# Will this change to a Trainium2 kernel pass its check?

The kernel runs 3 model parts in a row (fastc, vitl, phimoe) on the 8 cores of one Trainium2 chip. It is written with Tile and Bass and kept as a source tree under src/, which a build step joins into one file. The check builds it, runs it in the instruction-level simulator with the race detector on, and compares the outputs with a reference. The source before the change passes.

## The change

~~~diff
--- a/src/common/exchange.py
+++ b/src/common/exchange.py
@@ -14,20 +14,31 @@
     def gather(self, m, *moves):
         sems = [next(self.sems) for _ in moves]
         for arm in m.tc.SwitchCoreId([mybir.EngineType.Pool], n=128):
-            chip, rank = arm.logical // 8 * 8, arm.logical % 8
-            peers = [get_cc_xor_peer_info(chip + r, r) for r in range(1, 8)]
+            rank = arm.logical % 8
             if not rank:
                 self.cc.wait_entry_barrier(synchronizes=[out for out, _ in moves])
             for sem, (out, src) in zip(sems, moves):
                 if rank:
-                    to = peers[rank - 1]
-                    self.cc.remote_dma(out[:, rank, :], src, remote_sem=sem, pid=to.peer_pid, routing_id=to.peer_routing_id, dma_engine_mask=to.peer_dma_mask)
+                    self.cc.remote_dma(out[:, rank, :], src, remote_sem=sem, **route(arm, 0))
                 else:
-                    self.cc.wait_inc(sem, sum(p.peer_dma_mask.bit_count() for p in peers), acquire=[out])
+                    inc = sum(route(arm, r)["dma_engine_mask"].bit_count() for r in range(1, 8))
+                    self.cc.wait_inc(sem, inc, acquire=[out])
+    def from_core(self, m, rank, out, src):
+        sem = next(self.sems)
+        for arm in m.tc.SwitchCoreId([mybir.EngineType.Pool], n=128):
+            if arm.logical % 8 == rank:
+                for r in (0, 1, 2, 3, 4, 5, 6, 7):
+                    self.cc.remote_dma(out, src, remote_sem=sem, **route(arm, r))
+            else:
+                self.cc.wait_entry_barrier(synchronizes=[out])
+            self.cc.wait_inc(sem, route(arm, rank)["dma_engine_mask"].bit_count(), acquire=[out])
 @contextmanager
 def opened(m, outs, sends, stream=None):
     with m.tc.collective(replica_groups=EVERYONE, shared_outs=outs, sems=sends, stream=stream) as cc:
         yield Opened(cc)
+def route(arm, rank):
+    to = get_cc_xor_peer_info(arm.logical, arm.logical % 8 ^ rank)
+    return dict(pid=to.peer_pid, routing_id=to.peer_routing_id, dma_engine_mask=to.peer_dma_mask)
 def on_core_0(m, engine):
     for arm in m.tc.SwitchCoreId([engine], n=128):
         if arm.logical % 8 == 0:
--- a/src/phimoe/state.py
+++ b/src/phimoe/state.py
@@ -15,7 +15,7 @@
         self.flag = at("ph_flag", [128, 1], F32)
         self.avg = at("ph_avg", [128, 128], BF16)
         self.last_send = at("ph_last_send", [128, 8, ROWS], BF16)
-        self.last_got = at("ph_last_got", [128, 8, 8 * ROWS], BF16)
+        self.last_got = at("ph_last_got", [128, 8, ROWS], BF16)
         self.last_hid = at("ph_last_hid", [128, 4, ROWS], BF16)
         self.last_x = at("ph_last_x", [128, 8 * ROWS], F32)
         self.share = at("ph_share", [128, 8 * ROWS], BF16)
--- a/src/schedule.py
+++ b/src/schedule.py
@@ -31,15 +31,15 @@
     with opened(m, [f.V[:, :, 0:64]], 3, "values") as cc:
         values(m, f)
         cc.send(*values_to_heads(f))
-    stream.start(4, 5, 6, behind=(f.kT, f.V))
+    stream.start(4, 5, 6, 7, behind=(f.kT, f.V))
     with opened(m, [f.mix_got[0:84, :, :]], 1) as cc:
         fc_attend.attend(m, f)
         cc.send(fc_attend.to_owners(f))
     load_small(m, f, v, h)
-    stream.start(7, 8, 9, behind=(f.mix_got,))
+    stream.start(8, 9, behind=(f.mix_got,))
     with opened(m, [c[:, :, :, :] for c in v.c_all], 2) as cc:
         conv(m, f)
-        stream.start(10, 11)
+        stream.start(10)
         ffn(m, f, f.x, "f2", f.f2up, f.f2down, Fold(m, v), then_out(m, f), 5, now=(0,))
         turn_out(m, f, 0)
         cc.send(to_next(f, v, 0))
@@ -50,9 +50,9 @@
 def vitl(m, f, v, h, stream, y0_all):
     turn_bias(m, v)
     enter(m, v)
-    stream.start(12, 13, behind=v.c_all)
+    stream.start(11, 12, behind=v.c_all)
     aside(m, (), *to_rows(f, y0_all))
-    stream.start(14)
+    stream.start(13, 14)
     v.load_late(m, y0_all)
     with opened(m, [v.mix_got[:, :, :]], 1) as cc:
         vl_attend.attend(m, v)
@@ -63,7 +63,7 @@
     own = Own(m, v)
     with opened(m, [h.last_got[:, :, :]], 1) as cc:
         project(m, v, h)
-        cc.send(last_to_all(h))
+        last_to_all(m, h, cc)
     with opened(m, [h.shares[:, :, :]], 1) as cc:
         last_mlp(m, v, h, own)
         cc.send(shares_to_all(h))
--- a/src/vitl/last.py
+++ b/src/vitl/last.py
@@ -4,14 +4,13 @@
 from src.vitl.config import SLOPE
 def last_mlp(m, v, h, own):
     nc, pe, act, dve, rows = m.nc, m.pe, m.act, m.dve, slice(LAST, LAST + ROWS)
-    got = h.last_got[:, 7, :].rearrange("p (k t) -> p k t", t=ROWS)
     with section(m, "vl_last") as done:
         own.begin(done)
         own.up(8)
         ps = [m.arena.bank(6)[:, ROWS * j : ROWS * j + ROWS] for j in range(4)]
         for j in range(4):
             for k in range(8):
-                last = nc.tensor.matmul(ps[j], lhsT=v.up[0][:, k, 128 * j : 128 * j + 128], rhs=got[:, k, :], start=k == 0, stop=k == 7)
+                last = nc.tensor.matmul(ps[j], lhsT=v.up[0][:, k, 128 * j : 128 * j + 128], rhs=h.last_got[:, k, :], start=k == 0, stop=k == 7)
         act.wait(pe.did(last))
         for j in range(4):
             hid = act.did(nc.scalar.activation(out=h.last_hid[:, j, :], in_=ps[j], func=ACT.Silu, scale=SLOPE, bias=v.b_up[:, j : j + 1]))
--- a/src/vitl/project.py
+++ b/src/vitl/project.py
@@ -1,6 +1,5 @@
 from src.common.consts import add_row
 from src.common.engines import section
-from src.common.exchange import to_all
 from src.common.names import ALU
 from src.common.norms import Turner, in_turn
 from src.common.warm import keep_warm
@@ -47,6 +46,6 @@
         done.act = [v.mixT, v.cols.cols]
         done.dve = [v.mixT, v.cols.cols, v.xb, v.b_down, *s.own(), *s.xn, m.arena.pairs[2]]
         done.pool = [s.rstd, s.mv, m.const.half]
-def last_to_all(h):
-    return to_all(h.last_got[:, :, :], h.last_send[:, :, :].rearrange("p k t -> p (k t)"), "R p f -> S p R f")
+def last_to_all(m, h, cc):
+    cc.from_core(m, 7, h.last_got[:, :, :], h.last_send[:, :, :])
 
~~~

## Review

The diff makes last_to_all call a new method from_core in src/common/exchange.py and rewrites gather around a helper route. What do Opened, its semaphores, send and the wait after a send look like in that file before the change?

~~~text
$ cat -n src/common/exchange.py | sed -n '1,70p'
1	from contextlib import contextmanager
2	from concourse import mybir
3	from concourse.replica_groups import get_cc_xor_peer_info
4	from src.common.engines import whole
5	from src.common.names import EVERYONE
6	class Opened:
7	    def __init__(self, cc):
8	        self.cc, self.sems = cc, iter(cc.sems)
9	    def send(self, *moves):
10	        for out, src, kind, pattern, sizes in moves:
11	            sem = next(self.sems)
12	            inc = self.cc.remote_dma_broadcast_einops(out, src, remote_sem=sem, sizes=sizes, exact_deps=True, **{kind: pattern})
13	            self.cc.wait_inc(sem, inc, acquire=[out])
14	    def gather(self, m, *moves):
15	        sems = [next(self.sems) for _ in moves]
16	        for arm in m.tc.SwitchCoreId([mybir.EngineType.Pool], n=128):
17	            chip, rank = arm.logical // 8 * 8, arm.logical % 8
18	            peers = [get_cc_xor_peer_info(chip + r, r) for r in range(1, 8)]
19	            if not rank:
20	                self.cc.wait_entry_barrier(synchronizes=[out for out, _ in moves])
21	            for sem, (out, src) in zip(sems, moves):
22	                if rank:
23	                    to = peers[rank - 1]
24	                    self.cc.remote_dma(out[:, rank, :], src, remote_sem=sem, pid=to.peer_pid, routing_id=to.peer_routing_id, dma_engine_mask=to.peer_dma_mask)
25	                else:
26	                    self.cc.wait_inc(sem, sum(p.peer_dma_mask.bit_count() for p in peers), acquire=[out])
27	@contextmanager
28	def opened(m, outs, sends, stream=None):
29	    with m.tc.collective(replica_groups=EVERYONE, shared_outs=outs, sems=sends, stream=stream) as cc:
30	        yield Opened(cc)
31	def on_core_0(m, engine):
32	    for arm in m.tc.SwitchCoreId([engine], n=128):
33	        if arm.logical % 8 == 0:
34	            yield
35	def aside(m, behind, *moves):
36	    with opened(m, [out for out, *_ in moves], len(moves), "aside") as cc:
37	        if behind:
38	            m.nc.gpsimd.keepalive_nop([m.nc.gpsimd.lower_ap(whole(t)) for t in behind])
39	        cc.send(*moves)
40	def in_written_order(m):
41	    return m.tc.manual_schedule(engines={mybir.EngineType.Pool, mybir.EngineType.SP})
42	def to_all(out, src, pattern, **sizes):
43	    return out, src, "repeat", pattern, sizes or None
44	def swap(out, src, pattern, **sizes):
45	    return out, src, "rearrange", pattern, sizes or None
~~~

The file shows that send does one broadcast and one wait_inc per move, while gather calls remote_dma and wait_entry_barrier directly, as does the new from_core in the diff. Where does the library define those calls, the collective itself and get_cc_xor_peer_info?

~~~text
$ grep -rnE 'def (remote_dma|wait_entry_barrier|get_cc_xor_peer_info|collective|wait_inc|remote_dma_broadcast_einops|SwitchCoreId|_?entry_barrier)|peer_dma_mask|class .*Collective' lib/concourse
(library or docs, not printed)
~~~

The search pointed to replica_groups.py lines 536 and 551 for peer_dma_mask and get_cc_xor_peer_info, and to quad_alltoall.py line 747 for an overriding wait_inc; the definition of remote_dma was not in the part shown. Does get_cc_xor_peer_info in replica_groups.py accept an xor of 0, as route(arm, rank) gives for the core itself, and is the mask symmetric between two cores?

~~~text
$ cat -n lib/concourse/replica_groups.py | sed -n '528,605p'
(library or docs, not printed)
~~~

The search for definitions pointed to integration.py line 7088 for collective and to quad_alltoall.py line 736 for a subclass of TileCollectiveContext. At which lines of integration.py do the context, remote_dma, wait_inc and the entry barrier stand?

~~~text
$ grep -rnE 'class TileCollectiveContext|def .*(remote_dma|entry_barrier|wait_inc|exit|close|finish|_send|acquire|__enter__)|_entry_barrier_wait_once\(' lib/concourse/kernels/custom_comms/integration.py
(nothing)
~~~

replica_groups.py showed that an xor of 0 is not rejected by get_cc_xor_peer_info itself and that the mask comes from the ordered pair of cores; its symmetry was not shown. The integration.py search matched nothing, so that file did not show where the context and its barrier stand. The diff also moves stream.start groups: what stands around them in src/schedule.py, and in which order?

~~~text
$ cat -n src/schedule.py | sed -n '1,80p'
1	from src.common.exchange import aside, in_written_order, on_core_0, opened
2	from src.common.names import BF16, SP
3	from src.common.stream import Stream
4	from src.fastc import attend as fc_attend
5	from src.fastc.conv import conv
6	from src.fastc.config import EPS
7	from src.fastc.ffn import ffn, then_norm
8	from src.fastc.final import second_group, then_out, to_next, to_rows, turn_out
9	from src.fastc.qkv import queries_keys, to_heads, values, values_to_heads
10	from src.fastc.start import Meanwhile, load_small, start
11	from src.fastc.state import Fastc
12	from src.phimoe import attend as ph_attend
13	from src.phimoe.leave import leave, mix_to_all, y2_of_all
14	from src.phimoe.prepare import prepare
15	from src.phimoe.rows import shares_to_all
16	from src.phimoe.state import Phimoe
17	from src.vitl import attend as vl_attend
18	from src.vitl.config import PIECES
19	from src.vitl.enter import enter
20	from src.vitl.fold import Fold, fold_bias_now
21	from src.vitl.last import last_mlp
22	from src.vitl.mlp import Own, rest
23	from src.vitl.project import last_to_all, project, turn_bias
24	from src.vitl.state import Vitl
25	def fastc(m, f, v, h, stream):
26	    start(m, f, stream)
27	    ffn(m, f, f.xin, "f1", f.f1up, f.f1down, Meanwhile(m, f), then_norm(m, f, EPS), 3)
28	    with opened(m, [f.qT[0:64, :], f.kT[0:64, :]], 2) as cc:
29	        queries_keys(m, f)
30	        cc.send(*to_heads(f))
31	    with opened(m, [f.V[:, :, 0:64]], 3, "values") as cc:
32	        values(m, f)
33	        cc.send(*values_to_heads(f))
34	    stream.start(4, 5, 6, behind=(f.kT, f.V))
35	    with opened(m, [f.mix_got[0:84, :, :]], 1) as cc:
36	        fc_attend.attend(m, f)
37	        cc.send(fc_attend.to_owners(f))
38	    load_small(m, f, v, h)
39	    stream.start(7, 8, 9, behind=(f.mix_got,))
40	    with opened(m, [c[:, :, :, :] for c in v.c_all], 2) as cc:
41	        conv(m, f)
42	        stream.start(10, 11)
43	        ffn(m, f, f.x, "f2", f.f2up, f.f2down, Fold(m, v), then_out(m, f), 5, now=(0,))
44	        turn_out(m, f, 0)
45	        cc.send(to_next(f, v, 0))
46	        second_group(m, f)
47	        fold_bias_now(m, v)
48	        turn_out(m, f, 1)
49	        cc.send(to_next(f, v, 1))
50	def vitl(m, f, v, h, stream, y0_all):
51	    turn_bias(m, v)
52	    enter(m, v)
53	    stream.start(12, 13, behind=v.c_all)
54	    aside(m, (), *to_rows(f, y0_all))
55	    stream.start(14)
56	    v.load_late(m, y0_all)
57	    with opened(m, [v.mix_got[:, :, :]], 1) as cc:
58	        vl_attend.attend(m, v)
59	        cc.send(vl_attend.to_owners(v))
60	    m.nc.sync.dma_start(out=m.outs[0][:, :], in_=y0_all[:, :])
61	    prepare(m, h)
62	    stream.start(16, behind=(v.mix_got,))
63	    own = Own(m, v)
64	    with opened(m, [h.last_got[:, :, :]], 1) as cc:
65	        project(m, v, h)
66	        cc.send(last_to_all(h))
67	    with opened(m, [h.shares[:, :, :]], 1) as cc:
68	        last_mlp(m, v, h, own)
69	        cc.send(shares_to_all(h))
70	    stream.start(17, 15, 18, behind=(h.shares,))
71	    return own
72	def phimoe(m, v, h, own):
73	    store = m.nc.sync.dma_start
74	    rows = m.outs[1][:, :].rearrange("(r p) f -> p r f", p=128)
75	    def y1_out(i):
76	        cols = slice(PIECES[i][0], PIECES[i][0] + PIECES[i][1])
77	        store(out=rows[:, 0, cols], in_=v.y1[i][:, :])
78	        store(out=rows[:, 1:8, cols], in_=h.y1_all[i][:, 1:8, :])
79	    with opened(m, [h.mix_all[:, :, :]], 1) as cc:
80	        ph_attend.attend(m, h, own)
~~~

schedule.py lines 57 to 69 showed three collectives in a row, on v.mix_got, h.last_got and h.shares, with last_to_all inside the second. In which file of the library do wait_entry_barrier and remote_dma with a remote_sem stand, so that the barrier of a sending arm can be read?

~~~text
$ grep -rnE 'wait_entry_barrier|_entry_barrier_wait_once|def remote_dma\b|class TileCollectiveContext' lib/concourse
(library or docs, not printed)
~~~

The search pointed to tile.py: remote_dma at line 1108, wait_entry_barrier at line 1200, and _entry_barrier_wait_once at line 1416. What do remote_dma and wait_entry_barrier do there about the entry barrier?

~~~text
$ cat -n lib/concourse/tile.py | sed -n '1138,1217p'
(library or docs, not printed)
~~~

tile.py showed that a transfer carries the wait for the entry barrier if it is the collective's first operation in its basic block, and that wait_entry_barrier is for a core whose first operation there is no transfer; the lines did not show when a sender's source is free again. What does the class at line 603 say about the reuse of the source?

~~~text
$ cat -n lib/concourse/tile.py | sed -n '603,682p'
(library or docs, not printed)
~~~

Open hazards are the bytes around the smaller last_got, the streamed groups started earlier (7) or later (11, 13), and core 7's eight sends. Who places, writes and reads last_got, last_send, mix_got and the streamed pieces?

~~~text
$ grep -rnE 'last_send|ph_last_got|last_got =|mix_got =|mix_got\[|def at\b|at = |EVERYONE =|group=|Piece\(|ph_share|class Stream|\.arrived\(|stream\.(need|wait|ready)' src
src/vitl/project.py:22:    turner.flip(lambda k: v.mix_got[:, k, :], 8)
src/vitl/project.py:43:        sent = dve.did(nc.vector.tensor_copy(out=h.last_send[:, :, :], in_=v.hT[:, :, LAST : LAST + ROWS]))
src/vitl/project.py:44:        done.at(sent, h.last_send)
src/vitl/project.py:51:    return to_all(h.last_got[:, :, :], h.last_send[:, :, :].rearrange("p k t -> p (k t)"), "R p f -> S p R f")
src/vitl/state.py:24:        self.mix_got = at("vl_mix_got", [128, 8, 128], BF16)
src/vitl/attend.py:36:    return swap(v.mix_got[:, :, :], v.mix_send[:, :, :, :].rearrange("p s h c -> p s (h c)"), "R p S f -> S p R f")
src/schedule.py:35:    with opened(m, [f.mix_got[0:84, :, :]], 1) as cc:
src/schedule.py:57:    with opened(m, [v.mix_got[:, :, :]], 1) as cc:
src/common/arena.py:10:    def at(self, name, shape, dtype):
src/common/engines.py:22:    def at(self, tick, *tensors):
src/common/stream.py:7:class Stream:
src/common/names.py:8:EVERYONE = [list(range(8))]
src/common/consts.py:5:        at = m.arena.at
src/common/memory.py:98:    "ph_last_send": (59392, "project", "mlp"),
src/common/memory.py:100:    "ph_last_got": (27648, "project", "mlp"),
src/common/memory.py:107:    "ph_share": (12800, "mlp", "pattend"),
src/common/memory.py:108:    "ph_shares": (22528, "mlp", "pattend"),
src/common/norms.py:6:        at = m.arena.at
src/phimoe/state.py:17:        self.last_send = at("ph_last_send", [128, 8, ROWS], BF16)
src/phimoe/state.py:18:        self.last_got = at("ph_last_got", [128, 8, 8 * ROWS], BF16)
src/phimoe/state.py:21:        self.share = at("ph_share", [128, 8 * ROWS], BF16)
src/phimoe/state.py:22:        self.shares = at("ph_shares", [128, 8, 8 * ROWS], BF16)
src/build.py:85:        at = f"{path_of(self.name)}:{getattr(n, 'lineno', 0)}"
src/fastc/start.py:52:        for t in (*(x[:, :] for x in f.norm.xn), f.mix_got[:, :, :]):
src/fastc/state.py:16:        self.row_at = {k: (32 * (j % 4), j // 4) for j, k in enumerate(ROW_KEYS)}
src/fastc/state.py:43:        self.mix_got = at("fc_mix_got", [128, GROUPS, 512], BF16)
src/fastc/conv.py:59:            turner.flip(lambda k: f.mix_got[:, g, 128 * k : 128 * k + 128], 4)
src/fastc/ffn.py:24:    row, at = f.row("b_" + tag + "down")
src/fastc/attend.py:23:            at = [WINDOW * k + ROWS * g for k in range(10)]
src/fastc/attend.py:46:    return swap(f.mix_got[0:ROWS, :, :].rearrange("p g (r c) -> p g r c", c=64), f.mix_send[:, :, :, :], "R p S g c -> S p g R c")
~~~

The search showed fixed addresses in src/common/memory.py, with ph_last_got at 27648 and ph_last_send at 59392 for project to mlp, EVERYONE as one group of 0 to 7 at names.py line 8, and a swap over both ranks, R and S, into v.mix_got in attend.py line 36. It did not show the streamed pieces. What does src/common/stream.py do when start is called, and what guards a group's destination and its readers?

~~~text
$ cat -n src/common/stream.py | sed -n '1,80p'
1	from src.common.engines import section, whole
2	from src.common.memory import RING, RING_AT, SLOT
3	from src.common.names import BF16
4	def hold(m, tensors):
5	    if tensors:
6	        m.nc.sync.keepalive_nop([m.nc.sync.lower_ap(whole(t)) for t in tensors])
7	class Stream:
8	    def __init__(self, m):
9	        self.m, self.loads = m, {}
10	    def add(self, name, slot, inner, src):
11	        t = self.place(name, slot, inner, src.shape[0] // 128, src.shape[1])
12	        self.load(name, slot, t, [(t[:, :, :], src.rearrange("(k p) n -> p k n", p=128))])
13	        return t
14	    def place(self, name, slot, inner, k, n):
15	        return self.m.arena.on(name, [128, k, n], BF16, RING_AT + (slot % RING) * SLOT + inner)
16	    def add_at(self, name, slot, offset, src):
17	        t = self.m.arena.at(name, [128, src.shape[0] // 128, src.shape[1]], BF16) if offset is None else self.m.arena.on(name, [128, src.shape[0] // 128, src.shape[1]], BF16, offset)
18	        self.load(name, slot, t, [(t[:, :, :], src.rearrange("(k p) n -> p k n", p=128))])
19	        return t
20	    def load(self, name, slot, tensor, moves):
21	        self.loads.setdefault(slot, []).append((name, tensor, moves))
22	    def start(self, *slots, behind=()):
23	        with section(self.m, "load") as done:
24	            hold(self.m, behind)
25	            self.emit(done, *slots)
26	            next(iter(done.more.values())).extend(behind)
27	    def emit(self, done, *slots):
28	        for s in slots:
29	            for name, tensor, moves in self.loads.pop(s):
30	                sem = self.m.tc.alloc_semaphore("in_" + name)
31	                for out, src in moves:
32	                    self.m.nc.sync.dma_start(out=out, in_=src).then_inc(sem, 16)
33	                done.more[(sem, 16 * len(moves))] = [tensor]
~~~

In stream.py, place puts a tensor of slot s at RING_AT plus s modulo RING times SLOT plus an inner offset, and start issues the loads on nc.sync inside a section, so group 7 may share bytes with an older group; which one was not shown. A second hazard weighs more: receivers of from_core hear core 7 alone, so a fast core may signal the h.shares barrier early. Where does _entry_barrier_wait_once at tile.py line 1416 put the wait for the entry barrier?

~~~text
$ cat -n lib/concourse/tile.py | sed -n '1372,1451p'
(library or docs, not printed)
~~~

tile.py lines 1416 to 1429 showed that the wait for the entry barrier goes to the collective's first operation in a basic block; the wait's value and clearing were not shown. For the plain barrier, is there one set of semaphores or two in turn, and what follows when cores hear from one sender?

~~~text
$ grep -rnE 'alternate_barrier_sems|barrier_wait =|barrier_wait:|barrier_sem =|some_cores_skipped|all_arms_waited|signal(s|ling)? again|before (it|that|they) (was|were|has|have) (been )?counted|every core (hears|waits|receives)|hears? from|ahead of the switch|two sets|barrier sem' lib/concourse/tile.py
(library or docs, not printed)
~~~

The search pointed to tile.py lines 1857 and 1892 for alternate_barrier_sems, which exchange.py line 29 does not set. What follows when cores hear one sender was stated in no printed line for a plain barrier. Whether group 7 has an older tenant, and core 7's send to itself, stay open. Does the check report the h.shares signal as unordered with the h.last_got wait?

## Verdict

1. The change replaces the broadcast of h.last_send by eight remote_dma sends from core 7, shrinks h.last_got, and moves stream groups 7, 11 and 13.
2. Before, exchange.py lines 9-13 and project.py line 51 made each core receive from each peer. Each core's one send in that collective carries the wait for the entry barrier, so a core that had its receives knew that the peers had counted that barrier. attend.py line 36 still gives this for v.mix_got at schedule.py lines 57-59, so the barrier before is settled.
3. Now a receiver hears core 7 alone. Core 7's send proves that core 7 counted the h.last_got barrier, not that another receiver did. A fast receiver enters the h.shares collective at schedule.py line 67 and signals a slow receiver whose wait_entry_barrier is still pending.
4. Both collectives use the same groups and stream, and exchange.py line 29 sets no alternate_barrier_sems for either, so one barrier set serves both. The early increment can meet the older wait. This weighs most: likely a semaphore race.
5. The place of h.last_got is fixed (memory.py line 100) and the new tile is smaller at the same offset, so the shrink adds no shared bytes. The slice of rank 7 equals core 7's data under names.py line 8.
6. Open: the mask's symmetry, core 7's send to itself, and any older tenants and the readers of groups 7, 11 and 13; these weigh less.

Forecast: semaphore race.

## The check

~~~text
tile_stack_fastc_vitl_phimoe.py: 39 modules, 1861 lines
E   concourse.bass_interp.WorkerRaceCondition: Worker process crashed during simulation: 1 (exit code 1), 2 (exit code 1), 3 (exit code 1), 4 (exit code 1), 5 (exit code 1), 6 (exit code 1), 7 (exit code 1)
E   Worker 1 raised bass_rust.SemaphoreRace: core 7 (I-3390) increments semaphore 255:monotonic_255 from 82 to 84 and is ordered neither after Pool (I-3037)'s wait for it >= 80 nor after core 6 (I-2930) (incremented it to 66), core 1 (I-2930) (incremented it to 68), core 3 (I-2930) (incremented it to 70), core 7 (I-2930) (incremented it to 72), core 2 (I-2930) (incremented it to 74), core 5 (I-2930) (incremented it to 76), core 4 (I-2930) (incremented it to 78), core 0 (I-2930) (incremented it to 80), which that wait counted: on hardware it may land first and be what that wait saw instead.
E   (The other workers' errors are in this exception's `raised`, and on stderr.)
1 failed
~~~

## Finding the cause

The check answered yes: on core 0 the increment of semaphore 255 from 82 to 84 by core 7 is not ordered after the wait for 80. One cure to weigh is a barrier set that the next collective does not signal. Where in src are collectives opened, and with which stream names, and where is gather used?

~~~text
$ grep -rnE 'opened\(|aside\(|\.gather\(|from_core\(|"values"|"aside"|tc\.collective|in_written_order\(|alternate_barrier_sems' src
src/vitl/project.py:50:    cc.from_core(m, 7, h.last_got[:, :, :], h.last_send[:, :, :])
src/schedule.py:28:    with opened(m, [f.qT[0:64, :], f.kT[0:64, :]], 2) as cc:
src/schedule.py:31:    with opened(m, [f.V[:, :, 0:64]], 3, "values") as cc:
src/schedule.py:35:    with opened(m, [f.mix_got[0:84, :, :]], 1) as cc:
src/schedule.py:40:    with opened(m, [c[:, :, :, :] for c in v.c_all], 2) as cc:
src/schedule.py:54:    aside(m, (), *to_rows(f, y0_all))
src/schedule.py:57:    with opened(m, [v.mix_got[:, :, :]], 1) as cc:
src/schedule.py:64:    with opened(m, [h.last_got[:, :, :]], 1) as cc:
src/schedule.py:67:    with opened(m, [h.shares[:, :, :]], 1) as cc:
src/schedule.py:79:    with opened(m, [h.mix_all[:, :, :]], 1) as cc:
src/schedule.py:83:    with opened(m, [y1[0][0]], 1, "aside") as cc:
src/schedule.py:85:        cc.gather(m, y1[0])
src/schedule.py:86:    with opened(m, [h.y2_all[:, :], y1[1][0], y1[2][0]], 3) as cc:
src/schedule.py:89:        cc.gather(m, (y2_of_all(h), h.y2[:, :]), y1[1], y1[2])
src/schedule.py:101:    with in_written_order(m):
src/common/exchange.py:26:    def from_core(self, m, rank, out, src):
src/common/exchange.py:36:def opened(m, outs, sends, stream=None):
src/common/exchange.py:37:    with m.tc.collective(replica_groups=EVERYONE, shared_outs=outs, sems=sends, stream=stream) as cc:
src/common/exchange.py:46:def aside(m, behind, *moves):
src/common/exchange.py:47:    with opened(m, [out for out, *_ in moves], len(moves), "aside") as cc:
src/common/exchange.py:51:def in_written_order(m):
src/phimoe/state.py:14:        self.keys, self.values = (m.arena.on("ph_" + n, [128, OWN, 2, 128], BF16, FIXED_AT + b) for n, b in (("keys", 0), ("values", 8192)))
src/fastc/qkv.py:51:    with section(m, "values") as done:
~~~

schedule.py showed lines 57, 64, 67 and 79 without a stream name, "values" named at line 31 alone, and the gather at line 85 in stream "aside", away from the unnamed barrier. tile.py's earlier search pointed to line 763 for what a later ready signal waits on. Which arrivals do the ready signals wait for?

~~~text
$ cat -n lib/concourse/tile.py | sed -n '735,800p'
(library or docs, not printed)
~~~

The stream "values" is a candidate because nothing else in the schedule uses it after line 31. Does values_to_heads in src/fastc/qkv.py send from each core to each core, so that its barrier is settled?

~~~text
$ grep -rnE 'def values_to_heads|swap\(|to_all\(|return |import' src/fastc/qkv.py
1:from src.common.consts import add_row
2:from src.common.engines import section
3:from src.common.exchange import swap
4:from src.common.names import ACT, ALU
5:from src.common.norms import Turner, in_turn
6:from src.common.warm import keep_warm
7:from src.fastc.config import GROUPS, HALO, OWN, OWN_ROWS, ROWS
8:from src.fastc.ffn import add_bias
63:    return (swap(f.qT[0:64, HALO : HALO + 1280].rearrange("p (r t) -> p r t", t=OWN), f.qk[0:64, :, :], "R p S t -> S p R t"),
64:            swap(f.kT[0:64, :].rearrange("p (r t) -> p r t", t=OWN), f.qk[64:128, :, :], "R p S t -> S p R t"))
65:def values_to_heads(f):
66:    return (swap(f.V[0:HALF, 0:8, 0:64], f.v[0][:, :, :], "R p S c -> S p R c"),
67:            swap(f.V[HALF:128, 0:8, 0:64], f.v[1][0:48, :, :], "R p S c -> S p R c"),
68:            swap(f.V[:, 8:10, 0:64], f.v[1][48:HALF, :, :], "R (j p) S c -> S (R p) j c", p=16))
~~~

A second point decides the cure as well: what remains of the schedule after line 79, and does in_written_order at line 101 cover the whole of it, so that Pool keeps its order across streams?

~~~text
$ cat -n src/schedule.py | sed -n '64,115p'
64	    with opened(m, [h.last_got[:, :, :]], 1) as cc:
65	        project(m, v, h)
66	        last_to_all(m, h, cc)
67	    with opened(m, [h.shares[:, :, :]], 1) as cc:
68	        last_mlp(m, v, h, own)
69	        cc.send(shares_to_all(h))
70	    stream.start(17, 15, 18, behind=(h.shares,))
71	    return own
72	def phimoe(m, v, h, own):
73	    store = m.nc.sync.dma_start
74	    rows = m.outs[1][:, :].rearrange("(r p) f -> p r f", p=128)
75	    def y1_out(i):
76	        cols = slice(PIECES[i][0], PIECES[i][0] + PIECES[i][1])
77	        store(out=rows[:, 0, cols], in_=v.y1[i][:, :])
78	        store(out=rows[:, 1:8, cols], in_=h.y1_all[i][:, 1:8, :])
79	    with opened(m, [h.mix_all[:, :, :]], 1) as cc:
80	        ph_attend.attend(m, h, own)
81	        cc.send(mix_to_all(h))
82	    y1 = [(h.y1_all[i][:, :, :], v.y1[i][:, :]) for i in range(3)]
83	    with opened(m, [y1[0][0]], 1, "aside") as cc:
84	        rest(m, v, own, 32 - own.k)
85	        cc.gather(m, y1[0])
86	    with opened(m, [h.y2_all[:, :], y1[1][0], y1[2][0]], 3) as cc:
87	        leave(m, h, own)
88	        rest(m, v, own, 32)
89	        cc.gather(m, (y2_of_all(h), h.y2[:, :]), y1[1], y1[2])
90	    for _ in on_core_0(m, SP):
91	        y1_out(0)
92	        store(out=m.outs[2][:, 0:256], in_=h.y2[:, :])
93	        store(out=m.outs[2][:, 256:2048], in_=h.y2_all[:, 256:2048])
94	        y1_out(1)
95	        y1_out(2)
96	def run(m):
97	    y0_all = m.nc.dram_tensor("y0_all", [1280, 512], BF16)
98	    stream = Stream(m)
99	    f, v, h = Fastc(m, stream), Vitl(m, stream), Phimoe(m, stream)
100	    m.arena.check()
101	    with in_written_order(m):
102	        fastc(m, f, v, h, stream)
103	        phimoe(m, v, h, vitl(m, f, v, h, stream, y0_all))
~~~

qkv.py lines 66 to 68 showed three swaps, so each core receives from each peer on stream "values", and schedule.py lines 101 to 103 run all three parts inside in_written_order. The barrier of that stream has no later user in the grep over src. Does moving h.last_got onto it remove the early increment that the detector named?

The message names semaphore 255 on core 0: Pool I-3037 waits for 80, and core 7's I-3390 raises it from 82 to 84 without being ordered after that wait. Likely I-3037 is the wait_entry_barrier of the h.last_got collective and I-3390 the ready signal of h.shares at schedule.py line 67. Both are unnamed streams at lines 64 and 67 and share one barrier set. The change's line last_to_all(m, h, cc) set it off: from_core lets receipt prove that core 7 counted its barrier, while the broadcast proved it for each sender. Core 7 itself waits for its own copy and then signals, with core 0 perhaps still short of its count. In its own stream, the signal for h.shares raises another semaphore, whose last wait is settled by the swap into v.mix_got (attend.py line 36).

~~~diff
--- a/src/schedule.py
+++ b/src/schedule.py
@@ -61,7 +61,7 @@
     prepare(m, h)
     stream.start(16, behind=(v.mix_got,))
     own = Own(m, v)
-    with opened(m, [h.last_got[:, :, :]], 1) as cc:
+    with opened(m, [h.last_got[:, :, :]], 1, "values") as cc:
         project(m, v, h)
         last_to_all(m, h, cc)
     with opened(m, [h.shares[:, :, :]], 1) as cc:
~~~

The check likely passes: h.last_got takes the barrier of stream "values", which the swaps at qkv.py lines 66 to 68 settled and which no later collective signals, and h.shares follows v.mix_got on the unnamed barrier. The moved stream groups and core 7's send to itself remain the smaller risk.

~~~text
tile_stack_fastc_vitl_phimoe.py: 39 modules, 1861 lines
Relative error of output 0 in the simulator: 3.694e-03
Relative error of output 1 in the simulator: 4.542e-03
Relative error of output 2 in the simulator: 5.673e-03
1 passed
~~~

## Why

In src/schedule.py the collectives on h.last_got (line 64) and h.shares (line 67) were both unnamed. With from_core, arrivals in h.last_got came from core 7 alone, which does not show that other cores had counted the barrier. The check raised SemaphoreRace: core 7's increment of semaphore 255 from 82 to 84 was not ordered after core 0's Pool wait for 80. The message names no tile; with eight increments of 2 per opening, 80 fits the fifth unnamed one, line 64, and the later increment likely belongs to h.shares. The passing run differed only in moving h.last_got to stream "values", which bears out the shared barrier. In these runs, the one-sender exchange failed with another collective following on its stream and held as the last there; the original broadcast from every core held on the unnamed stream.

Read before the verdict: src/common/exchange.py:1-70, lib/concourse/replica_groups.py:528-605, src/schedule.py:1-80, lib/concourse/tile.py:1138-1217, lib/concourse/tile.py:603-682, src/common/stream.py:1-80, lib/concourse/tile.py:1372-1451.
